# Will this change to a Trainium2 kernel pass its check?

The kernel runs 3 model parts in a row (eva02, sana, gemma270) on the 8 cores of one Trainium2 chip. It is written with Tile and Bass and kept as a source tree under src/, which a build step joins into one file. The check builds it, runs it in the instruction-level simulator with the race detector on, and compares the outputs with a reference. The source before the change passes.

## The change

~~~diff
--- a/src/common/stream.py
+++ b/src/common/stream.py
@@ -1,5 +1,4 @@
 from src.common.arena import BF16, SLOTS, SLOT
-DEPTH = 2
 class Load:
     def __init__(self, shape, parts):
         self.shape, self.parts = shape, parts
@@ -41,8 +40,6 @@
                 lane, count = self.credit[n - SLOTS]
                 if lane is not None:
                     self.nc.sync.wait_ge(lane.sem, count)
-            if n > DEPTH:
-                self.nc.sync.wait_ge(self.filled[(n - DEPTH) % SLOTS], self.target[n - DEPTH])
             view = self.view(n)
             for pick, src in self.loads[n].parts:
                 self.nc.sync.dma_start(out=pick(view), in_=src).then_inc(self.filled[n % SLOTS], 16)
--- a/src/eva02/attention.py
+++ b/src/eva02/attention.py
@@ -30,6 +30,7 @@
     mx.unit(0, 1, 0)
     pr.finish((V, 1), range(3, 8))
     cache.load_values(env, s, t, s.pe, pr.last)
+    env.stream.lift("values", s, s.pe, pr.last)
     mx.unit(1, 1, 1)
     pr.values(0, 6, pr.free[6])
     mx.unit(2, 1, 0)
--- a/src/eva02/mlp_in.py
+++ b/src/eva02/mlp_in.py
@@ -22,8 +22,6 @@
         for k in range(8):
             v = nc.tensor.matmul(ar.bank(ch), t["own"][:, k, :], loads[k // 3][1][:, k % 3, c5], start=False, stop=k == 7)
         p = s.pe.sig(v)
-        if ch == 0:
-            env.stream.lift("mix", s, s.pe, p)
         norm.chunk(ar.bank(ch), (s.pe, p))
     for n, _ in loads:
         env.stream.give(s, n, p)
--- a/src/schedule.py
+++ b/src/schedule.py
@@ -14,8 +14,9 @@
     eva, sana, st = eva02_loads.loads(e), sana_loads.loads(s), env.stream
     st.add(eva[:1])
     st.fence("start")
-    st.add(eva[1:10])
-    st.fence("mix")
+    st.add(eva[1:4])
+    st.fence("values")
+    st.add(eva[4:10])
     st.add(gemma_loads.keys(g, 0))
     st.add(eva[10:])
     st.add(gemma_loads.keys(g, 1))
@@ -25,8 +26,9 @@
     st.add(gemma_loads.keys(g, 2))
     st.add(sana[9:12])
     st.add(gemma_loads.keys(g, 3))
+    st.add(sana[12:15])
     st.fence("states")
-    st.add(sana[12:])
+    st.add(sana[15:])
     st.add(gemma_loads.weights(g))
 def run(env, outs):
     add_loads(env)
~~~

## Review

The change drops the DEPTH wait in src/common/stream.py, moves fence "mix" to "values", and moves loads sana[12:15] ahead of fence "states". What do the stream's add, fence, lift, give and issue code do with slots and semaphores?

~~~text
$ cat -n src/common/stream.py | sed -n '1,80p'
1	from src.common.arena import BF16, SLOTS, SLOT
2	DEPTH = 2
3	class Load:
4	    def __init__(self, shape, parts):
5	        self.shape, self.parts = shape, parts
6	class Stream:
7	    def __init__(self, tc, arena):
8	        self.nc, self.arena = tc.nc, arena
9	        self.filled = [tc.alloc_semaphore(f"filled{i}") for i in range(SLOTS)]
10	        self.level = [0] * SLOTS
11	        self.slots = [arena.place(f"slot{i}", [128, SLOT // 2], BF16, "ring", i * SLOT) for i in range(SLOTS)]
12	        self.fences = {}
13	        self.loads, self.issued, self.taken, self.credit, self.target = [], 0, 0, {}, {}
14	    def add(self, loads):
15	        self.loads += loads
16	    def fence(self, name):
17	        self.fences[name] = len(self.loads)
18	    def lift(self, name, s, lane, count):
19	        del self.fences[name]
20	        self.pump(s, after=(lane, count))
21	    def slot(self, n):
22	        return self.slots[n % SLOTS]
23	    def view(self, n):
24	        shape = self.loads[n].shape
25	        size = 1
26	        for d in shape:
27	            size *= d
28	        flat = self.slot(n)[:, 0:size]
29	        if len(shape) == 1:
30	            return flat
31	        names = " ".join("abc"[:len(shape)])
32	        return flat.rearrange(f"p ({names}) -> p {names}", **dict(zip("abc", shape)))
33	    def pump(self, s, upto=None, after=None):
34	        if after:
35	            self.nc.sync.wait_ge(after[0].sem, after[1])
36	        while self.issued < min([upto or len(self.loads), len(self.loads), *self.fences.values()]):
37	            n = self.issued
38	            if n >= SLOTS:
39	                if n - SLOTS not in self.credit:
40	                    return
41	                lane, count = self.credit[n - SLOTS]
42	                if lane is not None:
43	                    self.nc.sync.wait_ge(lane.sem, count)
44	            if n > DEPTH:
45	                self.nc.sync.wait_ge(self.filled[(n - DEPTH) % SLOTS], self.target[n - DEPTH])
46	            view = self.view(n)
47	            for pick, src in self.loads[n].parts:
48	                self.nc.sync.dma_start(out=pick(view), in_=src).then_inc(self.filled[n % SLOTS], 16)
49	                self.level[n % SLOTS] += 16
50	            self.target[n] = self.level[n % SLOTS]
51	            s.hold(s.pe, max(s.pe.n, 1), self.slot(n))
52	            self.issued += 1
53	    def peek(self, n):
54	        return self.view(n)
55	    def landed(self, n):
56	        return self.filled[n % SLOTS], self.target[n]
57	    def take(self, s):
58	        n = self.taken
59	        self.taken += 1
60	        s.pe.wait_dma(self.filled[n % SLOTS], self.target[n])
61	        s.late.append((self.slot(n), lambda: n in self.credit))
62	        return n, self.view(n)
63	    def give(self, s, n, count):
64	        self.credit[n] = (s.pe, count)
65	        s.hold(s.pe, count, self.slot(n))
66	        self.pump(s)
67	    def settle(self):
68	        self.credit = {n: (None, 0) for n in self.credit}
69	def by_rows(src, k0, k1, pick=lambda v: v, cols=None, step=1):
70	    src = src[:, :] if cols is None else src[:, cols]
71	    out = []
72	    for k in range(k0, k1, step):
73	        n = min(step, k1 - k)
74	        part = src[k * 128:(k + n) * 128, :].rearrange("(k p) c -> p k c", k=n)
75	        out.append((lambda v, a=k - k0, b=k - k0 + n: pick(v)[:, a:b], part))
76	    return out
~~~

Stream code: pump stops at the smallest fence, at line 43 waits for the reader of load n - SLOTS, and at line 45 for load n - DEPTH to land. What does src/schedule.py add and lift, and in which order do the parts run?

~~~text
$ cat -n src/schedule.py | sed -n '1,80p'
1	from src.common import exchange
2	from src.common.outputs import Gathered
3	from src.eva02 import layer as eva02_layer
4	from src.eva02 import loads as eva02_loads
5	from src.eva02 import plan as eva02_plan
6	from src.gemma270 import layer as gemma_layer
7	from src.gemma270 import loads as gemma_loads
8	from src.gemma270 import plan as gemma_plan
9	from src.sana import layer as sana_layer
10	from src.sana import loads as sana_loads
11	from src.sana import plan as sana_plan
12	def add_loads(env):
13	    e, s, g = (lambda n: env.ins["eva02_" + n]), (lambda n: env.ins["sana_" + n]), (lambda n: env.ins["gemma270_" + n])
14	    eva, sana, st = eva02_loads.loads(e), sana_loads.loads(s), env.stream
15	    st.add(eva[:1])
16	    st.fence("start")
17	    st.add(eva[1:10])
18	    st.fence("mix")
19	    st.add(gemma_loads.keys(g, 0))
20	    st.add(eva[10:])
21	    st.add(gemma_loads.keys(g, 1))
22	    st.add(sana[:5])
23	    st.fence("stats")
24	    st.add(sana[5:9])
25	    st.add(gemma_loads.keys(g, 2))
26	    st.add(sana[9:12])
27	    st.add(gemma_loads.keys(g, 3))
28	    st.fence("states")
29	    st.add(sana[12:])
30	    st.add(gemma_loads.weights(g))
31	def run(env, outs):
32	    add_loads(env)
33	    t = env.arena.place_all(eva02_plan.PLAN | sana_plan.PLAN | gemma_plan.plan())
34	    y0, y1 = (Gathered(env, f"y{i}", t[n], w, outs[i]) for i, (n, w) in enumerate((("y", 1024), ("y1", 1152))))
35	    with exchange.opened(env.tc, t, [y0.rows, y1.rows]) as cc:
36	        ex = exchange.Exchange(env.tc, cc)
37	        sana_layer.enter_section(env, t, ex, eva02_layer.run(env, t, ex))
38	        y0.send(ex)
39	        up = sana_layer.attention_section(env, t, ex)
40	        y0.store(ex)
41	        sana_layer.mlp_sections(env, t, ex, up)
42	        y1.send(ex)
43	        y1.store(ex)
44	        gemma_layer.attention_section(env, t, ex)
45	        gemma_layer.mlp_sections(env, t, ex, outs[2])
~~~

The same stream lines show that a fence blocks issue until lift removes it by name. Hazards so far: a load taken before it is issued, slot reuse, a blocked sync queue. Where are take and give called?

~~~text
$ grep -rnE '\.take\(|\.give\(|stream' src
src/sana/layer.py:11:    env.stream.lift("states", s, s.pe, s.pe.n)
src/sana/layer.py:29:    env.stream.settle()
src/sana/layer.py:34:    env.stream.settle()
src/sana/layer.py:53:    env.stream.settle()
src/sana/layer.py:57:            env.stream.give(s, n, done[2])
src/sana/layer.py:69:    env.stream.settle()
src/sana/mlp.py:8:    loads = [env.stream.take(s) for _ in range(3)]
src/sana/mlp.py:16:        env.stream.give(s, n, p)
src/sana/mlp.py:42:            loads.append(env.stream.take(s))
src/sana/mlp.py:50:            env.stream.give(s, loads[k // 2][0], n)
src/sana/mlp.py:67:            loads.append(env.stream.take(s))
src/sana/enter.py:37:            load, w = env.stream.take(s)
src/sana/enter.py:44:            env.stream.give(s, load, done[-1] if u == 2 else s.pe.sig(v))
src/sana/loads.py:1:from src.common.stream import Load, by_rows
src/sana/attend.py:6:    loads = [env.stream.take(s) for _ in range(3)]
src/sana/attend.py:25:        env.stream.give(s, n, p)
src/schedule.py:14:    eva, sana, st = eva02_loads.loads(e), sana_loads.loads(s), env.stream
src/common/env.py:5:from src.common.stream import Stream
src/common/env.py:11:        self.lanes, self.stream, self.consts = Lanes(tc), Stream(tc, arena), Consts(tc, arena)
src/gemma270/layer.py:17:    env.stream.settle()
src/gemma270/mlp.py:20:    load, w = env.stream.take(s)
src/gemma270/mlp.py:28:    env.stream.give(s, load, done[1])
src/gemma270/mlp.py:37:    load, w = env.stream.take(s)
src/gemma270/mlp.py:43:    env.stream.give(s, load, p)
src/gemma270/project.py:16:    (a, wa), (b, wb), (c, wkv) = (env.stream.take(s) for _ in range(3))
src/gemma270/project.py:27:        env.stream.give(s, n, p_v)
src/gemma270/leave.py:6:    (a, wa), (b, wb) = env.stream.take(s), env.stream.take(s)
src/gemma270/leave.py:13:    env.stream.give(s, a, p)
src/gemma270/leave.py:14:    env.stream.give(s, b, p)
src/gemma270/cache.py:14:    load, w = env.stream.take(s)
src/gemma270/cache.py:28:    env.stream.give(s, load, p)
src/gemma270/loads.py:1:from src.common.stream import Load, by_rows
src/eva02/layer.py:12:    env.stream.settle()
src/eva02/layer.py:16:    env.stream.settle()
src/eva02/layer.py:20:    env.stream.settle()
src/eva02/layer.py:25:    env.stream.settle()
src/eva02/gate.py:14:            loads[j] = [env.stream.take(s) for _ in range(2)]
src/eva02/gate.py:26:                env.stream.give(s, loads[j][i][0], done[i])
src/eva02/attention.py:14:    env.stream.lift("start", s, s.pe, pr.last)
src/eva02/loads.py:1:from src.common.stream import Load, by_rows
(54 lines in all)
~~~

The counts of the loads decide where each fence falls in the ring of slots. Which ranges do the eva02 load loops run over?

~~~text
$ cat -n src/eva02/loads.py | sed -n '1,20p'
1	from src.common.stream import Load, by_rows
2	def loads(g):
3	    qkv = [part for i, n in enumerate(("w_q", "w_k", "w_v")) for part in by_rows(g(n), 0, 8, lambda v, i=i: v[:, i], step=8)]
4	    out = [Load((3, 8, 128), qkv)]
5	    for a, b in ((0, 3), (3, 6), (6, 8)):
6	        out.append(Load((b - a, 1024), by_rows(g("w_o"), a, b)))
7	    for j in range(3):
8	        out += [Load((8, 448), by_rows(g(n), 0, 8, cols=slice(j * 448, j * 448 + 448), step=2)) for n in ("w_gate", "w_up")]
9	    for u in range(3):
10	        out.append(Load((3, 1024), by_rows(g("w_down"), 3 * u, 3 * u + 3)))
11	    w = g("w_down")
12	    out.append(Load((2, 1024), [(lambda v: v[:, 0], w[1152:1280, :]), (lambda v: v[0:64, 1], w[1280:1344, :])]))
13	    return out
~~~

Keys 0 of gemma270 stand among the eva02 loads, keys 1 between the eva02 and sana loads, keys 2 and 3 among the sana loads. How many loads does keys return for each index, and how many does weights return?

~~~text
$ cat -n src/gemma270/loads.py | sed -n '1,50p'
1	from src.common.stream import Load, by_rows
2	KEY_TILES = ((0, 0, 9), (0, 9, 17), (1, 0, 9), (1, 9, 17))
3	def keys(g, i):
4	    b, t0, t1 = KEY_TILES[i]
5	    return [Load((t1 - t0, 256), [(lambda v: v, g("k_past")[b, 0].rearrange("(p t) e -> p t e", p=128)[:, t0:t1, :])])]
6	def weights(g):
7	    out = [Load((n, 1024), by_rows(g("w_q"), k, k + n)) for k, n in ((0, 3), (3, 2))]
8	    out.append(Load((2, 5, 256), [x for i, n in enumerate(("w_k", "w_v")) for x in by_rows(g(n), 0, 5, lambda v, i=i: v[:, i], step=5)]))
9	    out += [Load((n, 640), by_rows(g("w_o"), k, k + n, step=2)) for k, n in ((0, 5), (5, 3))]
10	    out.append(Load((2, 5, 256), [x for i, n in enumerate(("w_gate", "w_up")) for x in by_rows(g(n), 0, 5, lambda v, i=i: v[:, i], step=5)]))
11	    out.append(Load((2, 640), by_rows(g("w_down"), 0, 2, step=2)))
12	    return out
~~~

The earlier list of takes in src/ was cut at 40 lines. Which lines of src/eva02 take, give, lift or turn keys?

~~~text
$ grep -rnE 'stream|turn_keys|load_values' src/eva02
src/eva02/layer.py:12:    env.stream.settle()
src/eva02/layer.py:16:    env.stream.settle()
src/eva02/layer.py:20:    env.stream.settle()
src/eva02/layer.py:22:        s.hold_all(cache.turn_keys(env, s, t, 0, [2, 3], lanes=(s.act, s.dve)), env.arena.pairs[1])
src/eva02/layer.py:25:    env.stream.settle()
src/eva02/gate.py:14:            loads[j] = [env.stream.take(s) for _ in range(2)]
src/eva02/gate.py:26:                env.stream.give(s, loads[j][i][0], done[i])
src/eva02/attention.py:14:    env.stream.lift("start", s, s.pe, pr.last)
src/eva02/attention.py:32:    cache.load_values(env, s, t, s.pe, pr.last)
src/eva02/loads.py:1:from src.common.stream import Load, by_rows
src/eva02/hidden.py:43:            loads.append(env.stream.take(s))
src/eva02/hidden.py:45:                env.stream.lift("stats", s, s.pe, s.pe.n)
src/eva02/hidden.py:75:        env.stream.give(s, n, last[1])
src/eva02/own_norm.py:13:    env.stream.pump(s, 1)
src/eva02/own_norm.py:71:    nc, ar, v, w = env.nc, env.arena, env.vec_n, env.stream.peek(0)
src/eva02/own_norm.py:74:    s.pe.wait_dma(*env.stream.landed(0))
src/eva02/own_norm.py:82:    load, _ = env.stream.take(s)
src/eva02/own_norm.py:83:    env.stream.give(s, load, p)
src/eva02/own_norm.py:84:    s.hold(s.dve, s.dve.n, env.stream.slot(load))
src/eva02/own_norm.py:87:    nc, v, w = env.nc, env.vec_n, env.stream.peek(0)
src/eva02/own_norm.py:88:    s.dve.wait_dma(*env.stream.landed(0))
src/eva02/mlp_in.py:19:    loads = [env.stream.take(s) for _ in range(3)]
src/eva02/mlp_in.py:26:            env.stream.lift("mix", s, s.pe, p)
src/eva02/mlp_in.py:29:        env.stream.give(s, n, p)
~~~

Counting the load lists gives eva02 loads 0 to 9, keys 0 at 10, eva02 down at 11 to 14; "states" moves from 30 to 33. Which tiles share the ring region with the slots, according to src/common/arena.py?

~~~text
$ cat -n src/common/arena.py | sed -n '1,70p'
1	from concourse import mybir
2	F32, BF16 = mybir.dt.float32, mybir.dt.bfloat16
3	SLOT, SLOTS = 7168, 14
4	SIZES = {"consts": 6656, "rows": 5120, "cache": 34816, "land": 19520, "work": 46272, "ring": SLOTS * SLOT}
5	REGIONS, TOTAL = {}, 0
6	for _name, _size in SIZES.items():
7	    REGIONS[_name] = (TOTAL, _size)
8	    TOTAL += _size
9	class Arena:
10	    def __init__(self, nc, ctx):
11	        self.nc, self.base = nc, -(-nc.sbuf_base // 64) * 64
12	        ctx.enter_context(nc.sbuf_tensor("arena", [128, TOTAL + 64], mybir.dt.uint8))
13	        self.pairs = [ctx.enter_context(nc.psum_tensor(f"pair{i}", [128, 1024], F32)) for i in range(4)]
14	    def place(self, name, shape, dtype, region, at):
15	        size = mybir.dt.size(dtype)
16	        for n in shape[1:]:
17	            size *= n
18	        start, length = REGIONS[region]
19	        assert at % 32 == 0 and at + size <= length, (name, region, at, size, length)
20	        return self.nc.alloc_sbuf_tensor_at(name, shape, dtype, offset=self.base + start + at)
21	    def place_all(self, plan):
22	        return {n: self.place(n, *p) for n, p in plan.items()}
23	    def bank(self, i):
24	        return self.pairs[i // 2][:, i % 2 * 512:i % 2 * 512 + 512]
25	    def bank16(self, i):
26	        return self.bank(i).bitcast(BF16)
~~~

Load 0 is given at src/eva02/own_norm.py lines 82 to 84. Line 22 of src/eva02/layer.py turns keys 0 and settle stands at lines 12, 16, 20 and 25. Which section holds attention, and in which the mix and the gate?

~~~text
$ cat -n src/eva02/layer.py | sed -n '1,40p'
1	from src.eva02 import attention, gate, hidden, mlp_in, own_norm
2	from src.gemma270 import cache
3	def run(env, t, ex):
4	    section, g = env.lanes.section, lambda n: env.ins["eva02_" + n]
5	    with section("e_norm") as s:
6	        own_norm.run(env, s, t, g)
7	    for i in range(4):
8	        ex.to_partner(f"h{i}", t[f"b{i}"][:], t[f"a{i}"][:])
9	    with section("e_attention") as s:
10	        attention.run(env, s, t)
11	    ex.swap("mix", t["own"][:], t["mix"][:])
12	    env.stream.settle()
13	    with section("e_out") as s:
14	        loads = mlp_in.run(env, s, t)
15	    ex.to_partner("h_mlp", t["h2T_par"][:], t["h2T"][:])
16	    env.stream.settle()
17	    with section("e_gate") as s:
18	        gate.rest(env, s, t, loads)
19	    ex.to_partner("stats", t["stat_par"][:], t["stat"][:])
20	    env.stream.settle()
21	    with section("e_down") as s:
22	        s.hold_all(cache.turn_keys(env, s, t, 0, [2, 3], lanes=(s.act, s.dve)), env.arena.pairs[1])
23	        loads = hidden.down_partner(env, s, t)
24	    ex.to_partner("part", t["part_in"][:], t["part_out"][:])
25	    env.stream.settle()
26	    return loads
~~~

Sections e_norm and e_attention have no settle between them, so credit of load 0 is (s.pe, p) from e_norm when the new lift pumps in e_attention. Are lane semaphores shared or reset between sections in src/common/lanes.py?

~~~text
$ cat -n src/common/lanes.py | sed -n '1,70p'
1	from contextlib import contextmanager
2	class Lane:
3	    def __init__(self, eng, sem):
4	        self.eng, self.sem, self.n, self.seen = eng, sem, 0, {}
5	    def sig(self, inst):
6	        inst.then_inc(self.sem, 1)
7	        self.n += 1
8	        return self.n
9	    def wait(self, other, n):
10	        if n > self.seen.get(id(other), 0):
11	            self.seen[id(other)] = n
12	            self.eng.wait_ge(other.sem, n)
13	    def wait_dma(self, sem, n):
14	        self.eng.wait_ge(sem, n)
15	class Section:
16	    def __init__(self, nc, sems):
17	        self.pe, self.act, self.dve, self.pool = (
18	            Lane(e, s) for e, s in zip((nc.tensor, nc.scalar, nc.vector, nc.gpsimd), sems)
19	        )
20	        self.done, self.all, self.late, self.norm_read = {}, [], [], {}
21	    def hold(self, lane, n, *tensors):
22	        self.done.setdefault((lane.sem, n), []).extend(t[:] for t in tensors)
23	    def hold_all(self, waits, *tensors):
24	        for w in waits:
25	            self.hold(*w, *tensors)
26	    def uses(self, *tensors):
27	        self.all.extend(tensors)
28	    def close(self):
29	        for tensor, given in self.late:
30	            if not given():
31	                self.hold(self.pe, self.pe.n, tensor)
32	        lanes = [x for x in (self.pe, self.act, self.dve, self.pool) if x.n]
33	        for x in lanes:
34	            self.hold(x, x.n, *self.all)
35	        return self.done
36	class Lanes:
37	    def __init__(self, tc):
38	        self.tc = tc
39	        self.sets = [[tc.alloc_semaphore(f"{e}{i}") for e in ("pe", "act", "dve", "pool")] for i in range(2)]
40	        self.turn = 0
41	    @contextmanager
42	    def section(self, name):
43	        s = Section(self.tc.nc, self.sets[self.turn])
44	        self.turn ^= 1
45	        done = {}
46	        with self.tc.tile_critical(name=name, done=done):
47	            yield s
48	            done.update(s.close())
~~~

Lane counts start at 0 in each section while two semaphore sets alternate, so lift "values" would wait on e_norm's set, section e_norm being set 0 and e_attention set 1. How does tile_critical clear or reset semaphores and treat done?

~~~text
$ grep -rnE 'tile_critical|critical.*(sem|clear|reset)|sem_clear|clear_sem|reset_sem' docs
(library or docs, not printed)
~~~

The docs answer points to docs/trainium-docs/programming-models/02-tile.md from line 118 on, where sections and done are described. When does a done section reset its listed semaphores, and may another section wait on them in between?

~~~text
$ cat -n docs/trainium-docs/programming-models/02-tile.md | sed -n '116,190p'
(library or docs, not printed)
~~~

By the Tile page, the count of a semaphore listed in done= runs on, outside loops, from section to section until the context ends, and what it held when a section began is added to the constant values of the wait_ge calls in that body. The new lift waits in e_attention on e_norm's listed set. Loads 30 to 32 refill the slots of loads 16 to 18, which src/sana/enter.py gives at line 44 with done[-1] or a signal. Which readers use those slots there, and does the given count cover them?

~~~text
$ cat -n src/sana/enter.py | sed -n '18,70p'
18	    s.pe.wait(s.dve, b)
19	    for n in range(3):
20	        env.rows.open(env.consts.ones, ar.bank(n)[:, 0:384], "s_b_k", slice(n * 384, n * 384 + 384))
21	    s.act.wait(s.dve, a)
22	    c = s.act.sig(nc.scalar.copy(x[:, 1024:1152], x[:, 0:128]))
23	    s.hold(s.act, c, x)
24	    before = [(s.act, s.act.n), (s.dve, s.dve.n)]
25	    q = [norm.apply(xh[:, i * 256:i * 256 + 256], x[:, i * 256:i * 256 + 256]) for i in range(4)]
26	    tiles = [(xh[:, k % 8 * 128:k % 8 * 128 + 128], q[k % 8 // 2], v("s_g_a", k), v("s_b_a", k), t["hT_s"][:, k, :]) for k in range(9)]
27	    return Turner(nc, s, ar, env.consts.ident, tiles, [6, 7, 3], before, lanes=(s.act, s.dve)).all()
28	def keys_values(env, s, t, h):
29	    nc, ar, c = env.nc, env.arena, env.consts
30	    done, banks = [], {0: (0, 1, 2), 1: (3, 4, 5)}
31	    for i, key in enumerate(("s_b_k", "s_b_v")):
32	        if i:
33	            s.pe.wait(*h[8])
34	            for n in range(3):
35	                env.rows.open(c.ones, ar.bank(banks[i][n])[:, 0:384], key, slice(n * 384, n * 384 + 384))
36	        for u in range(3):
37	            load, w = env.stream.take(s)
38	            for k in range(3):
39	                s.pe.wait(*h[u * 3 + k])
40	                for n in range(3):
41	                    v = nc.tensor.matmul(ar.bank(banks[i][n])[:, 0:384], t["hT_s"][:, u * 3 + k, :], w[:, k, n * 384:n * 384 + 384], start=False, stop=u * 3 + k == 8)
42	                    if u * 3 + k == 8:
43	                        done.append(s.pe.sig(v))
44	            env.stream.give(s, load, done[-1] if u == 2 else s.pe.sig(v))
45	    got = []
46	    for n in range(3):
47	        s.act.wait(s.pe, done[n])
48	        k_read = s.act.sig(nc.scalar.activation(out=t["kk"][:, n * 384:n * 384 + 384], in_=ar.bank(banks[0][n])[:, 0:384], func=FN.Relu))
49	    for n in range(3):
50	        s.dve.wait(s.pe, done[3 + n])
51	        out = t["vv"][:, n * 12:n * 12 + 12, 0:32]
52	        got.append(s.dve.sig(nc.vector.tensor_copy(out, ar.bank(banks[1][n])[:, 0:384].rearrange("p (a b) -> p a b", b=32))))
53	    s.hold(s.act, k_read - 1, ar.pairs[0])
54	    s.hold(s.act, k_read, ar.pairs[1])
55	    s.hold(s.dve, got[0], ar.pairs[1])
56	    s.hold(s.dve, got[2], ar.pairs[2])
57	    return got
58	def state(env, s, t, v_ready):
59	    nc, ar = env.nc, env.arena
60	    s.pe.wait(s.act, s.act.n)
61	    s.pe.wait(s.pool, s.pool.n)
62	    ps = ar.bank(6)[:, 0:297].rearrange("p (j f) -> p j f", f=33)
63	    for j in range(9):
64	        s.pe.wait(s.dve, v_ready[j // 3])
65	        for q in range(4):
66	            v = nc.tensor.matmul(ps[q * 32:q * 32 + 32, j], t["kk"][:, j * 128 + q * 32:j * 128 + q * 32 + 32], t["vv"][:, 4 * j + q, :], start=True, stop=True)
67	    p = s.pe.sig(v)
68	    s.dve.wait(s.pe, p)
69	    s.hold(s.dve, s.dve.sig(nc.vector.tensor_copy(t["state"][:], ar.bank(6)[:, 0:297])), t["state"], ar.pairs[3])
70	def run(env, s, t, last):
~~~

src/sana/enter.py shows PE counts after the last matmul on each slot, which closes slots 2 to 4. The one open hazard is Tile's treatment of the wait on e_norm's PE semaphore. Does the changed kernel pass the check?

## Verdict

1. The change drops the DEPTH wait (src/common/stream.py lines 44-45), issues loads 4 to 14 after "values" in e_attention, and moves "states" from 30 to 33.
2. Slot reuse: DEPTH never waited for readers; line 43's credit does. Loads 30 to 32 refill slots 2 to 4 after loads 16 to 18; src/sana/enter.py line 44 records PE counts after the last matmul. Closed.
3. Landing: PE waits on filled in take (line 60), and load 0, read before its take, is waited for through landed(0) (src/eva02/own_norm.py lines 74 and 88), so an unlanded load is not read; a slot's next increments follow its credit. Closed.
4. Missing loads: "start" issues 1 to 3, which mlp_in.py line 19 takes; 4 to 13 are issued in e_attention, before e_out. Closed.
5. Heaviest risk: no settle stands between e_norm and e_attention (layer.py lines 5-12), so load 14 waits on e_norm's PE semaphore, set 0, with count p. Outside loops, the count of a semaphore listed in done= runs on until the context ends, and e_norm is the first section, so p is likely already reached. If Tile adds the entry count, sync waits for PE signals of e_out, whose loads 1 to 3 are issued; a hang is unlikely. This stays open, weighed as small.
6. The DVE read of slot 0 is held at own_norm.py line 84. Likely passes.

Forecast: passes.

## The check

~~~text
tile_stack_eva02_sana_gemma270.py: 42 modules, 1781 lines
Relative error of output 0 in the simulator: 4.780e-03
Relative error of output 1 in the simulator: 4.270e-03
Relative error of output 2 in the simulator: 5.732e-03
1 passed
~~~

## What the pass rests on

The check passed, with errors 4.780e-03, 4.270e-03 and 5.732e-03; no message speaks of the stale wait. Loads 30 to 32 now refill slots in s_enter. What do the docs or stubs of lib/concourse say of when a SemaphoreRace rather than a RaceCondition is raised?

~~~text
$ grep -rnE 'SemaphoreRace|RaceCondition|race_detect' lib/concourse
(library or docs, not printed)
~~~

The credit of load n - 14 stands before each refill in src/common/stream.py. Which lines of src/eva02/hidden.py take and give the eva02 down loads, 11 to 14?

~~~text
$ grep -rnE 'take|give|lift|turn_keys|def |section|last' src/eva02/hidden.py
4:def scalars(env, s, t):
17:def turned(env, s, t, tile, m, ready, banks, free, lanes):
28:def product(env, s, t, tile, k, ch, w, bank, first):
31:def down_partner(env, s, t):
40:    loads, last = [], {}
43:            loads.append(env.stream.take(s))
45:                env.stream.lift("stats", s, s.pe, s.pe.n)
54:                last[ch] = s.pe.sig(v)
56:    s.act.wait(s.pe, last[0])
58:    s.dve.wait(s.pe, last[1])
62:    s.hold(s.pe, last[1], t["hid"], t["h2T"])
65:def down_own(env, s, t, loads):
66:    last = {}
73:                last[ch] = s.pe.sig(v)
75:        env.stream.give(s, n, last[1])
77:    return last
78:def add_partner(env, s, t):
80:def residual(env, s, t, last, ch, ready):
82:    s.dve.wait(s.pe, last[ch])
~~~

SemaphoreRace is a subclass of RaceCondition at lines 41 to 42 of lib/concourse/race_detector.pyi; grep lines show no rule for it. In src/eva02/hidden.py down_own gives loads at line 75 with last[1]. In which order does enter.run turn keys 1 and call keys_values?

~~~text
$ cat -n src/sana/enter.py | sed -n '1,80p'
1	from src.common.norm import RowNorm
2	from src.common.ops import FN
3	from src.common.turn import Turner
4	from src.common.warm import spin
5	from src.eva02.hidden import add_partner, residual
6	from src.gemma270 import cache, hand
7	def first_norm(env, s, t, last, x2):
8	    nc, ar, x, xh, v = env.nc, env.arena, t["y"], t["xh_s"], env.vec_b
9	    norm = RowNorm(env, s, "s_a", 1e-5)
10	    a = residual(env, s, t, last, 0, x2)
11	    norm.chunk(x[:, 0:512], (s.dve, a))
12	    b = residual(env, s, t, last, 1, x2)
13	    s.hold(s.dve, b, x)
14	    norm.chunk(x[:, 0:128])
15	    norm.chunk(x[:, 512:1024], (s.dve, b))
16	    norm.finish()
17	    spin(nc, s, ar, 7, env.consts.ident, t["hidT"][:, 0, 0:4, :].rearrange("p a b -> p (a b)"), 14, [])
18	    s.pe.wait(s.dve, b)
19	    for n in range(3):
20	        env.rows.open(env.consts.ones, ar.bank(n)[:, 0:384], "s_b_k", slice(n * 384, n * 384 + 384))
21	    s.act.wait(s.dve, a)
22	    c = s.act.sig(nc.scalar.copy(x[:, 1024:1152], x[:, 0:128]))
23	    s.hold(s.act, c, x)
24	    before = [(s.act, s.act.n), (s.dve, s.dve.n)]
25	    q = [norm.apply(xh[:, i * 256:i * 256 + 256], x[:, i * 256:i * 256 + 256]) for i in range(4)]
26	    tiles = [(xh[:, k % 8 * 128:k % 8 * 128 + 128], q[k % 8 // 2], v("s_g_a", k), v("s_b_a", k), t["hT_s"][:, k, :]) for k in range(9)]
27	    return Turner(nc, s, ar, env.consts.ident, tiles, [6, 7, 3], before, lanes=(s.act, s.dve)).all()
28	def keys_values(env, s, t, h):
29	    nc, ar, c = env.nc, env.arena, env.consts
30	    done, banks = [], {0: (0, 1, 2), 1: (3, 4, 5)}
31	    for i, key in enumerate(("s_b_k", "s_b_v")):
32	        if i:
33	            s.pe.wait(*h[8])
34	            for n in range(3):
35	                env.rows.open(c.ones, ar.bank(banks[i][n])[:, 0:384], key, slice(n * 384, n * 384 + 384))
36	        for u in range(3):
37	            load, w = env.stream.take(s)
38	            for k in range(3):
39	                s.pe.wait(*h[u * 3 + k])
40	                for n in range(3):
41	                    v = nc.tensor.matmul(ar.bank(banks[i][n])[:, 0:384], t["hT_s"][:, u * 3 + k, :], w[:, k, n * 384:n * 384 + 384], start=False, stop=u * 3 + k == 8)
42	                    if u * 3 + k == 8:
43	                        done.append(s.pe.sig(v))
44	            env.stream.give(s, load, done[-1] if u == 2 else s.pe.sig(v))
45	    got = []
46	    for n in range(3):
47	        s.act.wait(s.pe, done[n])
48	        k_read = s.act.sig(nc.scalar.activation(out=t["kk"][:, n * 384:n * 384 + 384], in_=ar.bank(banks[0][n])[:, 0:384], func=FN.Relu))
49	    for n in range(3):
50	        s.dve.wait(s.pe, done[3 + n])
51	        out = t["vv"][:, n * 12:n * 12 + 12, 0:32]
52	        got.append(s.dve.sig(nc.vector.tensor_copy(out, ar.bank(banks[1][n])[:, 0:384].rearrange("p (a b) -> p a b", b=32))))
53	    s.hold(s.act, k_read - 1, ar.pairs[0])
54	    s.hold(s.act, k_read, ar.pairs[1])
55	    s.hold(s.dve, got[0], ar.pairs[1])
56	    s.hold(s.dve, got[2], ar.pairs[2])
57	    return got
58	def state(env, s, t, v_ready):
59	    nc, ar = env.nc, env.arena
60	    s.pe.wait(s.act, s.act.n)
61	    s.pe.wait(s.pool, s.pool.n)
62	    ps = ar.bank(6)[:, 0:297].rearrange("p (j f) -> p j f", f=33)
63	    for j in range(9):
64	        s.pe.wait(s.dve, v_ready[j // 3])
65	        for q in range(4):
66	            v = nc.tensor.matmul(ps[q * 32:q * 32 + 32, j], t["kk"][:, j * 128 + q * 32:j * 128 + q * 32 + 32], t["vv"][:, 4 * j + q, :], start=True, stop=True)
67	    p = s.pe.sig(v)
68	    s.dve.wait(s.pe, p)
69	    s.hold(s.dve, s.dve.sig(nc.vector.tensor_copy(t["state"][:], ar.bank(6)[:, 0:297])), t["state"], ar.pairs[3])
70	def run(env, s, t, last):
71	    nc = env.nc
72	    x2 = add_partner(env, s, t)
73	    s.pool.wait(s.pe, last[1])
74	    s.pool.sig(nc.gpsimd.memset(t["vv"][:, :, 32:33], 1.0))
75	    s.pool.sig(nc.gpsimd.memset(t["bd"][:], 0.0))
76	    hand.prepare(env, s, t)
77	    cache.turn_keys(env, s, t, 1, [4, 5], lanes=(s.act,))
78	    h = first_norm(env, s, t, last, x2)
79	    s.hold_all(h[-3:], t["hT_s"])
80	    state(env, s, t, keys_values(env, s, t, h))
~~~

Those lines show keys 1 turned before keys_values, so load 32 can be issued at the give of load 18 in s_enter. The last reads of load 18 in slot 4 are the matmuls n=0 to 2 at u * 3 + k == 8, with done[-3] signaled by the first. Does recording that first count make the refill race?

The count that src/sana/enter.py line 44 gives for load 18 is what sync waits for before load 32 refills slot 4, and the change moved load 32 ahead of "states" into s_enter. With done[-3], sync waits for the first of the last three matmuls, while the second still reads elements 2688 to 3072 and load 32, of shape (2, 1440), writes elements 0 to 2880. The PE wait on filled stands before these matmuls, so a data race on the slot, not a semaphore race, should result.

~~~diff
--- a/src/sana/enter.py
+++ b/src/sana/enter.py
@@ -41,7 +41,7 @@
                     v = nc.tensor.matmul(ar.bank(banks[i][n])[:, 0:384], t["hT_s"][:, u * 3 + k, :], w[:, k, n * 384:n * 384 + 384], start=False, stop=u * 3 + k == 8)
                     if u * 3 + k == 8:
                         done.append(s.pe.sig(v))
-            env.stream.give(s, load, done[-1] if u == 2 else s.pe.sig(v))
+            env.stream.give(s, load, done[-3] if u == 2 else s.pe.sig(v))
     got = []
     for n in range(3):
         s.act.wait(s.pe, done[n])
~~~

The build succeeds and the run stops with RaceCondition: the sync transfer of load 32 writes slot4 while a PE matmul of load 18 at src/sana/enter.py line 41 reads it without order.

~~~text
tile_stack_eva02_sana_gemma270.py: 42 modules, 1781 lines
E   concourse.bass_interp.WorkerRaceCondition: Worker process crashed during simulation: 2 (exit code 1), 7 (exit code 1), 8 (exit code 1)
E   Worker 2 raised bass_rust.RaceCondition: Single-core race (core 1)
E   WRITE(timed_kernel/slot4_98) without proper synchronization with prior op READ(timed_kernel/slot4_98) which is PE instruction #815, but this WRITE is only synchronized with PE instructions through #814. The current op is SDMA packets on HWDGE queue of SP (qSPDynamicHW) engines 0,1,2,3,4,5,6,7,8,9,10,11,12,13,14,15 (#129 on engine 0).
E   Prior Instruction I-5444 :  PE Matmult out=[dt.float32@pair0_set+512:[[1024, 128], [1, 384]]] in=[dt.bfloat16@timed_kernel/slot4_98_set+2688:[[3584, 128], [1, 384]], dt.bfloat16@timed_kernel/hT_s_186_set+1024:[[1152, 128], [1, 128]]] start_tensor_calc=False stop_tensor_calc=True tile_size=(128, 128) tile_position=(0, 0)  update:S[pe1]++1 layer=timed_kernel
E   Current Instruction I-5448 :  SP DMACopy out=[dt.bfloat16@timed_kernel/slot4_98_set+1440:[[3584, 128], [1, 1440]]] in=[dt.bfloat16@sana_w_mup_set+921600:[[1440, 128], [1, 1440]]] queue=qSPDynamicHW mode=Copy oob_is_err=True cce_op=AluOpType.bypass single_packet=False ant_dge_precooked=True  update:S[filled4]+=16 layer=timed_kernel
E   Prior READ AP: PhysicalAccessPattern(ap=[[3584, 128], [1, 384]], offset=2688, dtype=dt.bfloat16, dynamic_ap_info=None, memref='timed_kernel/slot4_98', memsetref='timed_kernel/slot4_98_set', shape_register=None, bass_ap=None)
E   Current WRITE AP: PhysicalAccessPattern(ap=[[3584, 128], [1, 1440]], offset=1440, dtype=dt.bfloat16, dynamic_ap_info=None, memref='timed_kernel/slot4_98', memsetref='timed_kernel/slot4_98_set', shape_register=None, bass_ap=None)
E   Shadow view of prior READ:1099
E   Shadow view of current WRITE:1131
E   Prior Instruction Traceback:
E     File "test_sim_stack_eva02_sana_gemma270.py", line 1161, in test_tile_stack_eva02_sana_gemma270
E       _rtest()
E     File "test_sim_stack_eva02_sana_gemma270.py", line 867, in test_tile_stack_eva02_sana_gemma270
E       _ret = tile_stack_eva02_sana_gemma270_kernel(tc, ins, outs)
E     File "src/main.py:17, in tile_stack_eva02_sana_gemma270_kernel
E       schedule__run(common_env__Env(tc, common_arena__Arena(tc.nc, ctx), ins), outs)
E     File "src/schedule.py:39, in schedule__run
E       sana_layer__enter_section(env, t, ex, eva02_layer__run(env, t, ex))
E     File "src/sana/layer.py:27, in sana_layer__enter_section
E       sana_enter__run(env, s, t, eva02_hidden__down_own(env, s, t, loads))
E     File "src/sana/enter.py:80, in sana_enter__run
E       sana_enter__state(env, s, t, sana_enter__keys_values(env, s, t, h))
E     File "src/sana/enter.py:41, in sana_enter__keys_values
E       v = nc.tensor.matmul(ar.bank(banks[i][n])[:, 0:384], t["hT_s"][:, u * 3 + k, :], w[:, k, n * 384:n * 384 + 384], start=False, stop=u * 3 + k == 8)
E   Current Instruction Traceback:
E     File "test_sim_stack_eva02_sana_gemma270.py", line 1161, in test_tile_stack_eva02_sana_gemma270
E       _rtest()
E     File "test_sim_stack_eva02_sana_gemma270.py", line 867, in test_tile_stack_eva02_sana_gemma270
E       _ret = tile_stack_eva02_sana_gemma270_kernel(tc, ins, outs)
E     File "src/main.py:17, in tile_stack_eva02_sana_gemma270_kernel
E       schedule__run(common_env__Env(tc, common_arena__Arena(tc.nc, ctx), ins), outs)
E     File "src/schedule.py:39, in schedule__run
E       sana_layer__enter_section(env, t, ex, eva02_layer__run(env, t, ex))
E     File "src/sana/layer.py:27, in sana_layer__enter_section
E       sana_enter__run(env, s, t, eva02_hidden__down_own(env, s, t, loads))
E     File "src/sana/enter.py:80, in sana_enter__run
E       sana_enter__state(env, s, t, sana_enter__keys_values(env, s, t, h))
E     File "src/sana/enter.py:44, in sana_enter__keys_values
E       env.stream.give(s, load, done[-3] if u == 2 else s.pe.sig(v))
E     File "src/common/stream.py:63, in give
...
E     File "src/common/stream.py:45, in pump
E       self.nc.sync.dma_start(out=pick(view), in_=src).then_inc(self.filled[n % common_arena__SLOTS], 16)
E   caused by RuntimeError: in instruction I-5448: OpDebugInfo(OpDebugInfoData { op_name: None, tensorizer_id: None, filename: Some("tile_stack_eva02_sana_gemma270.py"), lineno: Some(214), bass_funcname: Some("common_stream__Stream.pump"), kernel_name: Some("test_tile_stack_eva02_sana_gemma270:timed_kernel"), 
E   (The other workers' errors are in this exception's `raised`, and on stderr.)
1 failed
~~~

## Why

The change moves sana loads 12 to 14, stream loads 30 to 32, ahead of fence "states". Load 32 refills slot4, which load 18 used, and is now issued in s_enter, at the give of load 18. There sync waits for the PE count that src/sana/enter.py line 44 gives: done[-1], signaled by load 18's last matmul. With done[-3] the run raised RaceCondition: the write to slot4 was ordered behind PE instructions through #814 only, not behind matmul #815, which reads it. That bears out the count for load 32; the runs do not isolate the dropped DEPTH wait, fence "values", or load 14's wait on e_norm's PE semaphore.

In these runs, load 32's refill of slot4, issued in s_enter, held with the count of load 18's last matmul and raced with that of a matmul two earlier.

Read before the verdict: src/common/stream.py:1-80, src/schedule.py:1-80, src/eva02/loads.py:1-20, src/gemma270/loads.py:1-50, src/common/arena.py:1-70, src/eva02/layer.py:1-40, src/common/lanes.py:1-70, docs/trainium-docs/programming-models/02-tile.md:116-190, src/sana/enter.py:18-70.
